# Will this change to a Trainium2 kernel pass its check?

The kernel runs 3 model parts in a row (gemma270, modernb, openelm) on the 8 cores of one Trainium2 chip. It is written with Tile and Bass and kept as a source tree under src/, which a build step joins into one file. The check builds it, runs it in the instruction-level simulator with the race detector on, and compares the outputs with a reference. The source before the change passes.

## The change

~~~diff
--- a/src/modernb/attend.py
+++ b/src/modernb/attend.py
@@ -22,10 +22,9 @@
         if a >= len(self.score_banks):
             pe.wait_ge(self.sem["exp"], a - len(self.score_banks) + 1)
         out = self.score_banks[a % len(self.score_banks)][:, 0:512]
-        for part in range(2):
-            pick = core.tile(f"m.keys{part}")[:, :, a, :].rearrange("p r (j i) -> p j r i", i=16)
-            pe.matmul(out[:, cols(part, 256)], core.tile("m.q")[:, a].rearrange("p s n -> p (s n)"), pick, start=part == 0, stop=False, skip_group_check=True)
-        pe.matmul(out, core.tile("ident")[:], core.tile("m.mask")[:], start=False, stop=True, skip_group_check=True).then_inc(self.sem["scores"], 1)
+        pick = core.tile("m.keys")[:, :, a, :].rearrange("p r (j i) -> p j r i", i=16)
+        pe.matmul(out, core.tile("m.q")[:, a].rearrange("p s n -> p (s n)"), pick, start=True, stop=False)
+        pe.matmul(out, core.tile("ident")[:], core.tile("m.mask")[:], start=False, stop=True).then_inc(self.sem["scores"], 1)
     def top(self, a):
         v = self.core.nc.vector
         v.wait_ge(self.sem["scores"], a + 1)
@@ -67,7 +66,7 @@
             pe.wait_ge(self.sem["act_out"], a - 1)
             pe.wait_ge(self.sem["dve_out"], a - 1)
         for j in range(KEY_TILES):
-            done = pe.matmul(self.mix_banks[a % 2][:, 0:P], self.core.tile(f"m.vals{j // 2}")[:, j % 2, cols(a)], self.pt[a % 2][:, j, :], start=j == 0, stop=j == KEY_TILES - 1)
+            done = pe.matmul(self.mix_banks[a % 2][:, 0:P], self.core.tile("m.vals")[:, j, cols(a)], self.pt[a % 2][:, j, :], start=j == 0, stop=j == KEY_TILES - 1)
         done.then_inc(self.sem["mixed"], 1)
     def out(self, a, half):
         nc, rows = self.core.nc, slice(64 * half, 64 * half + 64)
@@ -76,7 +75,7 @@
         op(self.core.tile("m.mix")[rows, a, :], self.mix_banks[a % 2][rows, rows]).then_inc(self.sem[sem], 1)
     def run(self):
         core, sem = self.core, self.sem
-        tiles = [core.tile(t) for t in ("m.q", "m.keys0", "m.keys1", "m.mask", "m.vals0", "m.vals1", "m.mix", "ident")]
+        tiles = [core.tile(t) for t in ("m.q", "m.keys", "m.mask", "m.vals", "m.mix", "ident")]
         done = {(sem[k], PAIRS // 2 if k.endswith("copy") else PAIRS): [] for k in SIGNALS}
         work = [*self.score_banks, *self.turn_banks, *self.mix_banks, *self.p, *self.pt, self.tops, self.totals, self.invs]
         done[(sem["act_out"], PAIRS)] = done[(sem["dve_out"], PAIRS)] = tiles + work
--- a/src/modernb/config.py
+++ b/src/modernb/config.py
@@ -1,5 +1,4 @@
 TOKENS = 64
-HALF = 32
 DIM = 768
 DIM_TILES = 6
 PAIRS = 6
--- a/src/modernb/plan.py
+++ b/src/modernb/plan.py
@@ -1,10 +1,10 @@
 from src.common.arena import Buf
 from src.common.hw import BF16, F32, I32
 from src.common.stream import rows_of
-from src.modernb.config import DIM_TILES, HALF, HIDDEN_TILES, TOKENS
+from src.modernb.config import DIM_TILES, HIDDEN_TILES, TOKENS
 def buffers():
     n = TOKENS
-    b = [
+    return [
         Buf("m.turn_rows", [2, 4, 32], BF16, "late", "late", parts=n),
         Buf("m.turn_raw", [2, 32], BF16, "load", "late", parts=n),
         Buf("m.cos", [n], F32, "late", "m.qkv"),
@@ -15,23 +15,18 @@
         Buf("m.x", [DIM_TILES, n], BF16, "g1.postA", "m.out"),
         Buf("m.x1", [DIM_TILES, n], F32, "m.out", "m.ffn"),
         Buf("m.xb", [DIM_TILES, n], BF16, "m.out", "m.out"),
-        Buf("m.h", [DIM_TILES, n], BF16, "g1.postA", "m.qkv"),
+        Buf("m.h", [DIM_TILES, n], BF16, "m.qkv", "m.qkv"),
+        Buf("m.k", [DIM_TILES, n], BF16, "m.qkv", "m.att"),
+        Buf("m.v", [768], BF16, "m.qkv", "m.att", parts=n),
         Buf("m.q", [DIM_TILES, 2, n], BF16, "g1.postA", "m.att"),
+        Buf("m.keys", [8, DIM_TILES, n], BF16, "g1.ffnB", "m.att"),
+        Buf("m.vals", [4, 768], BF16, "g1.ffnB", "m.att"),
         Buf("m.mix", [DIM_TILES, n], BF16, "m.att", "m.out"),
         Buf("m.h2", [DIM_TILES, n], BF16, "m.out", "m.ffn"),
         Buf("m.hid", [HIDDEN_TILES, n], BF16, "m.ffn", "m.ffn"),
         Buf("m.y", [DIM_TILES, n], BF16, "m.ffn", "end"),
         Buf("m.y_rows", [768], BF16, "m.ffn", "end", parts=n),
     ]
-    for part in range(2):
-        first = "m.qkv" if part else "g1.postA"
-        b += [
-            Buf(f"m.k{part}", [DIM_TILES, HALF], BF16, first, "m.att"),
-            Buf(f"m.v{part}", [768], BF16, first, "m.att", parts=HALF),
-            Buf(f"m.keys{part}", [8, DIM_TILES, HALF], BF16, "g1.attB", "m.att"),
-            Buf(f"m.vals{part}", [2, 768], BF16, "g1.attB", "m.att"),
-        ]
-    return b
 def weights(ins):
     w = lambda name: ins[f"modernb_{name}"][:, :]
     return [
--- a/src/modernb/qkv.py
+++ b/src/modernb/qkv.py
@@ -4,51 +4,48 @@
 from src.common.hw import ACT, ALU, BF16, F32, P
 from src.common.matmul import chain, cols, project
 from src.common.order import as_written
-from src.modernb.config import DIM_TILES, G_A, HALF, TOKENS
+from src.modernb.config import DIM_TILES, G_A, TOKENS
 from src.modernb.norm import layer_norm
-def cut_of(part):
-    return slice(part * HALF, (part + 1) * HALF)
-def exchange(core, part):
-    return Exchange(core, [core.tile(f"m.{t}{part}") for t in ("keys", "vals")], 2)
+def exchange(core):
+    return Exchange(core, [core.tile("m.keys"), core.tile("m.vals")], 2)
 def take(core, g, engine):
     last = min(g.first + g.size, 2 * TOKENS)
     src = core.tile("g.x" + g.tag)[:, :, 0 : last - g.first].rearrange("p k (i s) -> p k i s", s=2)[:, :, :, 1]
     dst = core.tile("m.x")[:, :, g.first // 2 : last // 2]
     engine.tensor_copy(dst[:, 0:5, :], src)
     engine.tensor_copy(dst[:, 5, :], src[:, 0, :])
-def turned(core, banks, weight, h, part, scale):
+def turned(core, banks, weight, h, scale):
     nc = core.nc
-    shape = [P, DIM_TILES, HALF]
-    ps = view(core.arena.bank(banks[0], [DIM_TILES * HALF]), DIM_TILES, HALF)
+    shape = [P, DIM_TILES, TOKENS]
+    ps = view(core.arena.bank(banks[0], [DIM_TILES * TOKENS]), DIM_TILES, TOKENS)
     for o in range(DIM_TILES):
         project(core, ps[:, o, :], weight, cols(o), h, DIM_TILES)
     x = core.tmp("m_raw", shape, BF16)
     nc.scalar.activation(x[:], ps, ACT.Copy, scale=scale)
     a, b = core.tmp("work_a", shape, F32), core.tmp("work_b", shape, F32)
-    spread = lambda t: core.tile(t)[:, cut_of(part)].unsqueeze(1).to_broadcast(shape)
+    spread = lambda t: core.tile(t)[:].unsqueeze(1).to_broadcast(shape)
     nc.vector.tensor_tensor(a[:], x[:], spread("m.cos"), ALU.mult)
     ps, done = rope.rotated(core, banks[1], x[:].rearrange("p k n -> p (k n)"))
-    nc.vector.tensor_tensor(b[:], ps.rearrange("p (k n) -> p k n", n=HALF), spread("m.sin"), ALU.mult)
+    nc.vector.tensor_tensor(b[:], ps.rearrange("p (k n) -> p k n", n=TOKENS), spread("m.sin"), ALU.mult)
     return a, b, done
-def keys_values(core, part, ex, banks, gap):
+def keys_values(core, ex, banks):
     nc, w = core.nc, core.stream
-    x, h = (core.tile(t)[:, :, cut_of(part)] for t in ("m.x", "m.h"))
-    k, v, keys, vals = (core.tile(f"m.{t}{part}") for t in ("k", "v", "keys", "vals"))
+    x, h, k, v, keys, vals = (core.tile("m." + t) for t in ("x", "h", "k", "v", "keys", "vals"))
     with as_written(core, "PE"):
-        layer_norm(core, h, x, x, G_A, banks[0:2], gap)
-        a, b, _ = turned(core, banks[1:3], w["m.w_k"], h, part, 1.0)
+        layer_norm(core, h[:], x[:], x[:], G_A, banks[0:2])
+        a, b, _ = turned(core, banks[1:3], w["m.w_k"], h, 1.0)
         nc.vector.tensor_tensor(k[:], a[:], b[:], ALU.add)
         ex.gather(keys[:].rearrange("p r k n -> p r (k n)"), k[:].rearrange("p k n -> p (k n)"), "R p f -> S p R f", keys)
         for half in range(2):
             ps, out = core.arena.bank(banks[half], [384]), slice(384 * half, 384 * half + 384)
-            chain(core, ps[0:HALF, 0:384], [(h[:, d, :], w["m.w_v"][:, d, out]) for d in range(DIM_TILES)])
-            nc.scalar.copy(v[:, out], ps[0:HALF, 0:384])
+            chain(core, ps[0:TOKENS, 0:384], [(h[:, d, :], w["m.w_v"][:, d, out]) for d in range(DIM_TILES)])
+            nc.scalar.copy(v[:, out], ps[0:TOKENS, 0:384])
         ex.gather(vals[:], v[:], "R (j i) e -> S (R i) j e", vals, i=16)
-def queries(core, part, banks):
+def queries(core, banks):
     with as_written(core, "PE"):
-        a, b, matmul = turned(core, banks, core.stream["m.w_q"], core.tile("m.h")[:, :, cut_of(part)], part, 0.125)
+        a, b, matmul = turned(core, banks, core.stream["m.w_q"], core.tile("m.h"), 0.125)
     for head in range(2):
         rows = slice(64 * head, 64 * head + 64)
-        done = core.nc.vector.tensor_tensor(core.tile("m.q")[rows, :, head, cut_of(part)], a[rows], b[rows], ALU.add)
+        done = core.nc.vector.tensor_tensor(core.tile("m.q")[rows, :, head, :], a[rows], b[rows], ALU.add)
     return matmul, done
 
--- a/src/schedule.py
+++ b/src/schedule.py
@@ -110,15 +110,11 @@
         g_attend.attend(core, 1, B)
         m_qkv.take(core, A, core.nc.gpsimd)
         core.nc.gpsimd.memset(core.tile("m.q")[:], 0.0)
-        ex = m_qkv.exchange(core, 0)
-        m_qkv.keys_values(core, 0, ex, (3, 3, 3), gap=0)
-        ex.close()
         g_project.project_out(core, 1, B)
-        _, done = m_qkv.queries(core, 0, (3, 3))
         g_output.send(core, A, (3, 3))
-    ex = m_qkv.exchange(core, 1)
+    ex = m_qkv.exchange(core)
     core.stream.release("g1.w_o")
-    ffn = Ffn(core, 1, B, [done])
+    ffn = Ffn(core, 1, B)
     core.stream.release(*g_plan.gated_weights(1))
     with behind(core, *ffn.end):
         ffn.add()
@@ -127,15 +123,15 @@
 def modernb(core, ex):
     weights = o_plan.weights(core.ins)
     core.stream.queue(weights[:1])
-    m_qkv.keys_values(core, 1, ex, (6, 5, 4), gap=1600)
+    m_qkv.keys_values(core, ex, (6, 5, 4))
     ex.close()
-    last = m_qkv.queries(core, 1, (6, 5))
+    last = m_qkv.queries(core, (6, 5))
     core.stream.release("m.w_k", "m.w_v", "m.w_q")
     with behind(core, *last):
         for n in range(5):
             o_cache.key_columns(core, n)
     core.stream.release("o.k_past")
-    core.stream.hold(core.tile("m.keys1"), core.tile("m.vals1"))
+    core.stream.hold(core.tile("m.keys"), core.tile("m.vals"))
     core.stream.queue([*weights[1:3], *o_plan.cache(core)[1:], *weights[3:]])
     m_attend.attend(core)
     m_project.project_out(core)
~~~

## Review

The diff merges two halves of keys and values into one exchange and drops the first half from src/schedule.py. This look asks which phases stand before the hunks at lines 110 to 124 and 127 to 141.

~~~text
$ cat -n src/schedule.py | sed -n '1,80p'
1	from src.common import consts, core as core_module
2	from src.common.arena import Arena, Buf
3	from src.common.hw import BF16, F32
4	from src.common.order import as_written, behind
5	from src.common.stream import Stream
6	from src.gemma270 import attend as g_attend, config as g_config, load as g_load, output as g_output, plan as g_plan, project as g_project, qkv as g_qkv
7	from src.gemma270.config import A, B
8	from src.gemma270.ffn import Ffn
9	from src.modernb import attend as m_attend, config as m_config, ffn as m_ffn, load as m_load, output as m_output, plan as m_plan, project as m_project, qkv as m_qkv
10	from src.openelm import attend as o_attend, cache as o_cache, config as o_config, ffn as o_ffn, output as o_output, plan as o_plan, project as o_project, qkv as o_qkv
11	STAGES = ["load"] + g_plan.STAGES[:2] + ["late"] + g_plan.STAGES[2:]
12	STAGES += ["o.cache", "m.qkv", "m.att", "m.out", "m.ffn", "o.qkv", "o.att", "o.out", "o.ffn", "end"]
13	def buffers():
14	    shared = [
15	        Buf("tables", [132], F32, "load", "late"),
16	        Buf("gain_rows", [128], BF16, "load", "load", parts=18),
17	        Buf("gain_rows2", [128], BF16, "load", "late", parts=70),
18	        Buf("gains", [88], F32, "load", "end"),
19	        Buf("ident", [128], BF16, "load", "end"),
20	        Buf("ones", [128], BF16, "load", "end"),
21	        Buf("zeros", [512], BF16, "load", "end"),
22	        Buf("head_ones", [128], BF16, "load", "end"),
23	        Buf("turn", [128], BF16, "late", "end"),
24	        Buf("owner", [4], BF16, "late", "end"),
25	        Buf("mine", [8], F32, "load", "end"),
26	        Buf("where", [2], F32, "load", "late"),
27	        Buf("eps", [8], F32, "load", "end"),
28	    ]
29	    return shared + g_plan.buffers() + m_plan.buffers() + o_plan.buffers()
30	def scale_gains(core, parts):
31	    g = core.tile("gains")
32	    for first, count, scale, shift in parts:
33	        consts.affine(core, g[:, first : first + count], g[:, first : first + count], scale, shift)
34	def begin(core):
35	    core.act.want("Exp")
36	    consts.make(core)
37	    g_load.key_positions(core)
38	    x, turn = g_load.loads(core)
39	    stream, nc = core.stream, core.nc
40	    gains = core.tile("gain_rows"), core.tile("gain_rows2")
41	    stream.aside(nc.scalar, "gains", gains[0], consts.gain_pieces(0, g_config.early_gains(core.ins)))
42	    rows = g_config.late_gains(core.ins) + m_config.gain_rows(core.ins) + o_config.gain_rows(core.ins)
43	    stream.aside(nc.scalar, "late_gains", gains[1], consts.gain_pieces(18, rows))
44	    consts.where(core)
45	    for name, load in (("angles", m_load.loads(core)), ("tables", consts.table_load(core)), ("mine", consts.mine_load(core))):
46	        stream.aside(nc.gpsimd, name, *load)
47	    weights = g_plan.weights(core.ins, 0)
48	    stream.queue([x, weights[0], turn, *weights[1:]])
49	    g_load.x_to_columns(core)
50	    consts.gain_columns(core, gains[0], 0, 18)
51	    root = 640.0**0.5
52	    scale_gains(core, [(g_config.G_A, 10, root, root), (g_config.G_KN, 4, 16.0, 0.0)])
53	    g_load.turns_to_columns(core)
54	def late_gains(core):
55	    consts.gain_columns(core, core.tile("gain_rows2"), 18, 88)
56	    root = 640.0**0.5
57	    scale_gains(core, [(g_config.G_A2, 30, root, root), (m_config.G_A, 24, 768.0**0.5, 0.0), (o_config.G_M, 12, 1536.0**0.5, 0.0), (o_config.G_KN, 1, 8.0, 0.0)])
58	def late_tables(core):
59	    consts.unpack_tables(core)
60	    m_load.key_positions(core)
61	    m_load.to_columns(core)
62	    m_load.mask(core)
63	def gemma(core):
64	    ex = g_qkv.exchange(core, 0)
65	    g_qkv.tables(core, 0, "k")
66	    g_qkv.keys_values(core, 0, A, ex)
67	    sent, matmul = g_qkv.keys_values(core, 0, B, ex)
68	    ex.close()
69	    core.stream.queue([*g_plan.weights(core.ins, 1), *m_plan.weights(core.ins), o_plan.cache(core)[0]])
70	    g_qkv.tables(core, 0, "q")
71	    with behind(core, matmul), as_written(core, "PE"):
72	        _, turned = g_qkv.queries(core, 0, A)
73	        last = g_qkv.queries(core, 0, B)
74	    core.stream.release("g0.w_k", "g0.w_v", "g0.w_q")
75	    with behind(core, turned, sent):
76	        g_load.mask(core)
77	    with behind(core, *last, sent):
78	        late_gains(core)
79	        late_tables(core)
80	    return second_layer(core, *first_layer(core))
~~~

Lines 11-12 form STAGES from g_plan.STAGES, with m.qkv after o.cache; where the half exchanges stood is still unseen here, lines 81 on being unread. This look asks, in the rest of src/schedule.py, what is live and what is released around the merged exchange.

~~~text
$ cat -n src/schedule.py | sed -n '80,159p'
80	    return second_layer(core, *first_layer(core))
81	def first_layer(core):
82	    g_attend.attend(core, 0, A)
83	    g_project.project_out(core, 0, A)
84	    ffn = Ffn(core, 0, A)
85	    with behind(core, *ffn.end):
86	        ffn.add(warm=False)
87	        g_attend.attend(core, 0, B)
88	    ex = g_qkv.exchange(core, 1)
89	    g_qkv.tables(core, 1)
90	    g_qkv.keys_values(core, 1, A, ex, gap=0)
91	    g_project.project_out(core, 0, B)
92	    core.stream.release("g0.w_o")
93	    _, turned = g_qkv.queries(core, 1, A)
94	    ffn = Ffn(core, 0, B, [turned])
95	    core.stream.release(*g_plan.gated_weights(0))
96	    return ffn, ex
97	def second_layer(core, before, ex):
98	    with behind(core, *before.end):
99	        before.add(warm=False)
100	        g_attend.attend(core, 1, A)
101	    g_qkv.keys_values(core, 1, B, ex, gap=0)
102	    ex.close()
103	    g_project.project_out(core, 1, A, warm=False)
104	    core.stream.hold(core.tile("g1.keysB"), core.tile("g1.valsB"))
105	    _, turned = g_qkv.queries(core, 1, B)
106	    core.stream.release("g1.w_k", "g1.w_v", "g1.w_q")
107	    ffn = Ffn(core, 1, A, [turned])
108	    with behind(core, *ffn.end):
109	        ffn.add(warm=False)
110	        g_attend.attend(core, 1, B)
111	        m_qkv.take(core, A, core.nc.gpsimd)
112	        core.nc.gpsimd.memset(core.tile("m.q")[:], 0.0)
113	        ex = m_qkv.exchange(core, 0)
114	        m_qkv.keys_values(core, 0, ex, (3, 3, 3), gap=0)
115	        ex.close()
116	        g_project.project_out(core, 1, B)
117	        _, done = m_qkv.queries(core, 0, (3, 3))
118	        g_output.send(core, A, (3, 3))
119	    ex = m_qkv.exchange(core, 1)
120	    core.stream.release("g1.w_o")
121	    ffn = Ffn(core, 1, B, [done])
122	    core.stream.release(*g_plan.gated_weights(1))
123	    with behind(core, *ffn.end):
124	        ffn.add()
125	        m_qkv.take(core, B, core.nc.vector)
126	    return ex
127	def modernb(core, ex):
128	    weights = o_plan.weights(core.ins)
129	    core.stream.queue(weights[:1])
130	    m_qkv.keys_values(core, 1, ex, (6, 5, 4), gap=1600)
131	    ex.close()
132	    last = m_qkv.queries(core, 1, (6, 5))
133	    core.stream.release("m.w_k", "m.w_v", "m.w_q")
134	    with behind(core, *last):
135	        for n in range(5):
136	            o_cache.key_columns(core, n)
137	    core.stream.release("o.k_past")
138	    core.stream.hold(core.tile("m.keys1"), core.tile("m.vals1"))
139	    core.stream.queue([*weights[1:3], *o_plan.cache(core)[1:], *weights[3:]])
140	    m_attend.attend(core)
141	    m_project.project_out(core)
142	    g_output.send(core, B, (5, 6))
143	    core.stream.release("m.w_o")
144	    o_cache.value_rows(core)
145	    core.stream.release("o.v_past")
146	    m_ffn.ffn(core)
147	    core.stream.release("m.w_gate", "m.w_up", "m.w_down")
148	def openelm(core):
149	    o_qkv.take(core)
150	    values = o_qkv.values(core, o_qkv.qkv(core))
151	    core.nc.gpsimd.memset(core.tile("o.q")[:], 0.0)
152	    o_qkv.place(core)
153	    for copy in values:
154	        core.nc.scalar.copy(*copy)
155	    o_attend.attend(core)
156	    core.nc.vector.memset(core.tile("o.parts")[:], 0.0)
157	    o_project.project_out(core)
158	    m_output.send(core)
159	    o_ffn.ffn(core)
~~~

Lines 11-12 of src/schedule.py take stage names from g_plan.STAGES, and the diff changes the first stage of m.keys, m.vals and m.h. This look asks the order of the g1 stages and which gemma tiles live in which of them.

~~~text
$ cat -n src/gemma270/plan.py | sed -n '1,75p'
1	from src.common.arena import Buf
2	from src.common.hw import BF16, F32, I32
3	from src.common.stream import rows_of
4	from src.gemma270.config import A, DIM_TILES, GROUPS, HIDDEN_TILES, LAYERS, TOKENS
5	STAGES = ["g0.preA", "g0.preB", "g0.attA", "g0.outA", "g0.ffnA", "g0.attB", "g0.postA", "g1.preA", "g0.outB", "g0.ffnB"]
6	STAGES += ["g1.attA", "g1.preB", "g1.outA", "g1.ffnA", "g1.attB", "g1.postA", "g1.outB", "g1.send", "g1.ffnB", "g1.postB"]
7	def buffers():
8	    n = TOKENS
9	    b = [
10	        Buf("g.x_rows", [2, 640], BF16, "load", "load", parts=80),
11	        Buf("g.turn_rows", [2, 2, 128], BF16, "load", "load", parts=80),
12	        Buf("g.cos", [n], F32, "load", "g1.preA"),
13	        Buf("g.sin", [n], F32, "load", "g1.preA"),
14	        Buf("g.key_pos", [256], I32, "load", "g0.preB"),
15	        Buf("g.mask", [256], BF16, "g0.preB", "g1.attB"),
16	    ]
17	    for g in GROUPS:
18	        b.append(Buf("g.x" + g.tag, [DIM_TILES, g.size], F32, "load", "g1.send" if g is A else "m.out"))
19	        first = "g1.send" if g is A else "m.out"
20	        b.append(Buf("g.y" + g.tag, [DIM_TILES, g.size], BF16, first, first))
21	        b.append(Buf("g.y_rows" + g.tag, [2, 640], BF16, first, "end", parts=g.size // 2))
22	    for i in range(LAYERS):
23	        for kind in ("qc", "qs", "kc", "ks"):
24	            b.append(Buf(f"g{i}.{kind}", [2, n], F32, f"g{i}.preA" if i == 0 else "g0.postA", f"g{i}.preB"))
25	        for g in GROUPS:
26	            s, t, m = f"g{i}.", g.tag, g.size
27	            early = "load" if i == 0 else "g0.ffnA"
28	            end = "attB" if g is A else "ffnB"
29	            b += [
30	                Buf(s + "h" + t, [DIM_TILES, m], BF16, s + "pre" + t, s + "pre" + ("B" if i == 0 else t)),
31	                Buf(s + "k" + t, [2, m], BF16, s + "pre" + t, s + "att" + t),
32	                Buf(s + "v" + t, [256], BF16, s + "pre" + t, s + "att" + t, parts=m),
33	                Buf(s + "q" + t, [2, g.blocks, 4, 32], BF16, s + "pre" + t, s + "att" + t),
34	                Buf(s + "qsq" + t, [2, g.blocks, 4, 32], BF16, s + "pre" + t, s + "att" + t),
35	                Buf(s + "rq" + t, [g.blocks], F32, s + "att" + t, s + "att" + t),
36	                Buf(s + "keys" + t, [8, 2, m], BF16, early, s + "attB"),
37	                Buf(s + "vals" + t, [g.key_tiles, 256], BF16, early, s + "attB"),
38	                Buf(s + "mix" + t, [2, 4, m], BF16, s + "att" + t, s + "out" + t),
39	                Buf(s + "h2" + t, [DIM_TILES, m], BF16, s + "out" + t, s + end),
40	                Buf(s + "r2" + t, [m], F32, s + "out" + t, s + end),
41	                Buf(s + "eps2" + t, [m], F32, s + "out" + t, f"g{i}.postA" if g is A else "g1.postB" if i else "g1.preB"),
42	                Buf(s + "hid" + t, [HIDDEN_TILES, m], BF16, s + "ffn" + t, s + end),
43	            ]
44	    return b
45	def weights(ins, i):
46	    w = lambda name: ins[f"gemma270_{name}"][i]
47	    s = f"g{i}."
48	    loads = [
49	        (s + "w_k", rows_of(w("w_k"), 5), [5, 256]),
50	        (s + "w_v", rows_of(w("w_v"), 5), [5, 256]),
51	        (s + "w_q", rows_of(w("w_q"), 5), [5, 1024]),
52	        (s + "w_o", rows_of(w("w_o"), 8), [8, 640]),
53	    ]
54	    for c in range(4):
55	        cols = slice(512 * c, 512 * c + 512)
56	        loads.append((f"{s}w_gate{c}", rows_of(w("w_gate")[:, cols], 5), [5, 512]))
57	        loads.append((f"{s}w_up{c}", rows_of(w("w_up")[:, cols], 5), [5, 512]))
58	        loads.append((f"{s}w_down{c}", rows_of(w("w_down")[cols, :], 4), [4, 640]))
59	    return loads
60	def gated_weights(i):
61	    return [f"g{i}.w_{kind}{c}" for c in range(4) for kind in ("gate", "up", "down")]
~~~

src/modernb/plan.py takes Buf from src.common.arena, and the diff alters the first stage of several buffers. This look asks how the arena turns stages into byte offsets.

~~~text
$ cat -n src/common/arena.py | sed -n '1,80p'
1	from src.common.hw import BANK_BYTES, BANK_F32, BF16, F32, P, width
2	SBUF_BYTES = 207 * 1024
3	SCRATCH_BYTES = 27 * 1024 + 512
4	class Buf:
5	    def __init__(self, name, shape, dtype, first, last, parts=P):
6	        self.name, self.shape, self.dtype, self.first, self.last, self.parts = name, list(shape), dtype, first, last, parts
7	        size = width(dtype)
8	        for n in shape:
9	            size *= n
10	        self.bytes = -(-size // 32) * 32
11	        self.offset = None
12	def lay_out(bufs, stages):
13	    order = {s: i for i, s in enumerate(stages)}
14	    top, done = 0, []
15	    for b in sorted(bufs, key=lambda b: -b.bytes):
16	        lo, hi = order[b.first], order[b.last]
17	        assert lo <= hi, b.name
18	        near = sorted((d for d in done if order[d.first] <= hi and order[d.last] >= lo), key=lambda d: d.offset)
19	        at = 0
20	        for d in near:
21	            if at + b.bytes <= d.offset:
22	                break
23	            at = max(at, d.offset + d.bytes)
24	        b.offset = at
25	        done.append(b)
26	        top = max(top, at + b.bytes)
27	    return top
28	class Arena:
29	    def __init__(self, tc, stack, bufs, stages):
30	        self.bufs = {b.name: b for b in bufs}
31	        assert len(self.bufs) == len(bufs)
32	        self.fixed = lay_out(bufs, stages)
33	        self.ring_bytes = (SBUF_BYTES - SCRATCH_BYTES - self.fixed) // 64 * 64
34	        assert self.ring_bytes > 0
35	        self.sbuf = stack.enter_context(tc.sbuf_pool(name="arena", bufs=1))
36	        self.psum = stack.enter_context(tc.psum_pool(name="banks", bufs=1))
37	        self.at = 0
38	        self.count = 0
39	        self.tiles = {}
40	    def tile(self, name):
41	        if name not in self.tiles:
42	            b = self.bufs[name]
43	            self.tiles[name] = self.sbuf.tile([b.parts, *b.shape], b.dtype, name=f"a_{b.name}", tag=f"a_{b.name}", offset=b.offset)
44	        return self.tiles[name]
45	    def chunk(self, name, shape, dtype=BF16, parts=P):
46	        at, self.at = self.last_chunk = self.next_chunk(shape, dtype)
47	        return self.sbuf.tile([parts, *shape], dtype, name=f"w_{name}", tag=f"w_{name}", offset=self.fixed + at)
48	    def next_chunk(self, shape, dtype=BF16):
49	        size = width(dtype)
50	        for n in shape:
51	            size *= n
52	        size = -(-size // 64) * 64
53	        at = self.at if self.at + size <= self.ring_bytes else 0
54	        return at, at + size
55	    def bank(self, first, shape, dtype=F32, parts=P):
56	        size = width(dtype)
57	        for n in shape:
58	            size *= n
59	        banks = -(-size // BANK_BYTES)
60	        assert first + banks <= 8
61	        self.count += 1
62	        whole = self.psum.tile([P, banks * BANK_F32 * 4 // width(dtype)], dtype, name=f"b{first}_{self.count}", tag=f"b{first}_{self.count}", offset=first * BANK_BYTES)
63	        return whole
64	def view(tile, *dims, parts=P, start=0):
65	    n = 1
66	    for d in dims:
67	        n *= d
68	    flat = tile[0:parts, start : start + n]
69	    if len(dims) == 1:
70	        return flat
71	    names = "abcd"[: len(dims)]
72	    return flat.rearrange(f"p ({' '.join(names)}) -> p {' '.join(names)}", **dict(zip(names, dims)))
~~~

The plan puts g1.keysA, g1.keysB, g1.valsA and g1.valsB live to g1.attB, while m.keys now starts at g1.ffnB; lay_out allows both the same bytes. Peers write m.keys remotely. This look asks where Exchange is defined and used.

~~~text
$ grep -rnE 'class Exchange|Exchange\(|\.gather\(|\.close\(\)|def (exchange|behind|hold|as_written|layer_norm|tmp)|HALF|(keys|vals|k|v)[01]\b|\{part\}|work_a|m_raw' src
src/modernb/norm.py:4:def layer_norm(core, out, x, xb, first_gain, banks, gap=1600):
src/modernb/config.py:2:HALF = 32
src/modernb/plan.py:4:from src.modernb.config import DIM_TILES, HALF, HIDDEN_TILES, TOKENS
src/modernb/plan.py:29:            Buf(f"m.k{part}", [DIM_TILES, HALF], BF16, first, "m.att"),
src/modernb/plan.py:30:            Buf(f"m.v{part}", [768], BF16, first, "m.att", parts=HALF),
src/modernb/plan.py:31:            Buf(f"m.keys{part}", [8, DIM_TILES, HALF], BF16, "g1.attB", "m.att"),
src/modernb/plan.py:32:            Buf(f"m.vals{part}", [2, 768], BF16, "g1.attB", "m.att"),
src/modernb/attend.py:26:            pick = core.tile(f"m.keys{part}")[:, :, a, :].rearrange("p r (j i) -> p j r i", i=16)
src/modernb/attend.py:79:        tiles = [core.tile(t) for t in ("m.q", "m.keys0", "m.keys1", "m.mask", "m.vals0", "m.vals1", "m.mix", "ident")]
src/modernb/qkv.py:7:from src.modernb.config import DIM_TILES, G_A, HALF, TOKENS
src/modernb/qkv.py:10:    return slice(part * HALF, (part + 1) * HALF)
src/modernb/qkv.py:11:def exchange(core, part):
src/modernb/qkv.py:12:    return Exchange(core, [core.tile(f"m.{t}{part}") for t in ("keys", "vals")], 2)
src/modernb/qkv.py:21:    shape = [P, DIM_TILES, HALF]
src/modernb/qkv.py:22:    ps = view(core.arena.bank(banks[0], [DIM_TILES * HALF]), DIM_TILES, HALF)
src/modernb/qkv.py:25:    x = core.tmp("m_raw", shape, BF16)
src/modernb/qkv.py:27:    a, b = core.tmp("work_a", shape, F32), core.tmp("work_b", shape, F32)
src/modernb/qkv.py:31:    nc.vector.tensor_tensor(b[:], ps.rearrange("p (k n) -> p k n", n=HALF), spread("m.sin"), ALU.mult)
src/modernb/qkv.py:36:    k, v, keys, vals = (core.tile(f"m.{t}{part}") for t in ("k", "v", "keys", "vals"))
src/modernb/qkv.py:41:        ex.gather(keys[:].rearrange("p r k n -> p r (k n)"), k[:].rearrange("p k n -> p (k n)"), "R p f -> S p R f", keys)
src/modernb/qkv.py:44:            chain(core, ps[0:HALF, 0:384], [(h[:, d, :], w["m.w_v"][:, d, out]) for d in range(DIM_TILES)])
src/modernb/qkv.py:45:            nc.scalar.copy(v[:, out], ps[0:HALF, 0:384])
src/modernb/qkv.py:46:        ex.gather(vals[:], v[:], "R (j i) e -> S (R i) j e", vals, i=16)
src/schedule.py:68:    ex.close()
src/schedule.py:102:    ex.close()
src/schedule.py:115:        ex.close()
src/schedule.py:131:    ex.close()
src/schedule.py:138:    core.stream.hold(core.tile("m.keys1"), core.tile("m.vals1"))
src/common/core.py:15:    def tmp(self, tag, shape, dtype, bufs=2):
src/common/stream.py:46:    def hold(self, *tiles):
src/common/order.py:10:def as_written(core, *engines):
src/common/order.py:14:def behind(core, *earlier):
src/common/rope.py:7:    a = core.tmp("work_a", [P, 2, n], F32)
src/common/rope.py:18:    a = core.tmp("work_a", [P, heads, 2, n], F32)
src/common/exchange.py:3:class Exchange:
src/common/exchange.py:15:        self.stack.close()
src/common/norms.py:29:    z = core.tmp("work_a", [P, *shape], F32)
src/gemma270/project.py:18:    z = core.tmp("work_a", shape, F32)
src/gemma270/qkv.py:15:def exchange(core, i):
src/gemma270/qkv.py:16:    return Exchange(core, [core.tile(f"g{i}.{t}{g.tag}") for g in GROUPS for t in ("keys", "vals")], 4)
(49 lines in all)
~~~

The grep placed Exchange in src/common/exchange.py at line 3; src/gemma270/qkv.py:15-16 builds it over all four g tiles. This look asks how Exchange learns that every peer's destination tiles are free and how it counts arrivals.

~~~text
$ cat -n src/common/exchange.py | sed -n '1,70p'
1	from contextlib import ExitStack
2	from src.common.hw import ALL_CORES
3	class Exchange:
4	    def __init__(self, core, outs, sems):
5	        self.stack = ExitStack()
6	        self.cc = self.stack.enter_context(core.tc.collective(replica_groups=ALL_CORES, shared_outs=[o[:] for o in outs], sems=sems))
7	        self.slot = 0
8	    def gather(self, dst, src, pattern, whole, **sizes):
9	        sem = self.cc.sems[self.slot]
10	        self.slot += 1
11	        inc = self.cc.remote_dma_broadcast_einops(dst, src, remote_sem=sem, repeat=pattern, sizes=sizes or None)
12	        self.cc.wait_inc(sem, inc, acquire=[whole[:]])
13	        return self.cc.last_trigger
14	    def close(self):
15	        self.stack.close()
~~~

The grep named core.tmp at src/common/core.py:15, and the diff doubles the shapes given to m_raw, work_a and work_b. This look asks how core.tmp takes scratch for those tags.

~~~text
$ cat -n src/common/core.py | sed -n '1,60p'
1	from src.common.acttable import ActTable
2	from src.common.gated import Gated
3	from src.common.warm import Warm
4	class Core:
5	    def __init__(self, tc, ins, outs, arena, scratch):
6	        self.tc, self.nc, self.ins, self.outs, self.arena, self.scratch = tc, tc.nc, ins, outs, arena, scratch
7	        self.pid = tc.nc.sync.partition_id()
8	        self.pool_pid = tc.nc.gpsimd.partition_id()
9	        self.columns = {}
10	        self.act = ActTable(self)
11	        self.warm = Warm(self)
12	        self.gated = Gated(self)
13	    def tile(self, name):
14	        return self.arena.tile(name)
15	    def tmp(self, tag, shape, dtype, bufs=2):
16	        return self.scratch.tile(list(shape), dtype, name=tag, tag=tag, bufs=bufs)
17	    def eps(self, value):
18	        if value not in self.columns:
19	            self.columns[value] = len(self.columns)
20	            at = self.columns[value]
21	            self.nc.vector.memset(self.tile("eps")[:, at : at + 1], value)
22	        at = self.columns[value]
23	        return self.tile("eps")[:, at : at + 1]
24	    def gain_block(self, first, tiles, n):
25	        return self.tile("gains")[:, first : first + tiles].unsqueeze(2).to_broadcast([128, tiles, n])
26	    def gain(self, row):
27	        return self.tile("gains")[:, row : row + 1]
~~~

The grep named src/modernb/attend.py:26 and 79 as lines with the half tiles. This look asks, in the unchanged lines, how p, pt and vals order the keys, so that the merged layout can be compared with the old one.

~~~text
$ cat -n src/modernb/attend.py | sed -n '1,80p'
1	from src.common.arena import view
2	from src.common.hw import ACT, ALU, AX, BF16, F32, P
3	from src.common.matmul import cols
4	from src.common.order import after
5	from src.modernb.config import KEY_TILES, PAIRS
6	SCORE_BANKS, TURN_BANKS, MIX_BANKS = (0, 1, 2), (3, 4), (5, 6)
7	SIGNALS = ("scores", "top", "exp", "inverse", "scaled", "turned", "act_copy", "dve_copy", "mixed", "act_out", "dve_out")
8	class Attention:
9	    def __init__(self, core):
10	        self.core = core
11	        self.sem = {k: core.tc.alloc_semaphore(f"attend_{k}") for k in SIGNALS}
12	        banks = lambda numbers, n, dtype=F32: [core.arena.bank(b, [n], dtype) for b in numbers]
13	        self.score_banks, self.mix_banks = banks(SCORE_BANKS, 512), banks(MIX_BANKS, P)
14	        self.turn_banks = banks(TURN_BANKS, 512, BF16)
15	        self.p = [core.tmp("probs", [P, 512], BF16) for _ in range(2)]
16	        self.pt = [core.tmp("turned", [P, KEY_TILES, P], BF16) for _ in range(2)]
17	        self.tops, self.totals, self.invs = (core.tmp(t, [P, PAIRS], F32, 1) for t in ("m_tops", "m_totals", "m_invs"))
18	    def copied(self, engine, a):
19	        engine.wait_ge(self.sem["dve_copy" if a % 2 else "act_copy"], a // 2 + 1)
20	    def scores(self, a):
21	        pe, core = self.core.nc.tensor, self.core
22	        if a >= len(self.score_banks):
23	            pe.wait_ge(self.sem["exp"], a - len(self.score_banks) + 1)
24	        out = self.score_banks[a % len(self.score_banks)][:, 0:512]
25	        for part in range(2):
26	            pick = core.tile(f"m.keys{part}")[:, :, a, :].rearrange("p r (j i) -> p j r i", i=16)
27	            pe.matmul(out[:, cols(part, 256)], core.tile("m.q")[:, a].rearrange("p s n -> p (s n)"), pick, start=part == 0, stop=False, skip_group_check=True)
28	        pe.matmul(out, core.tile("ident")[:], core.tile("m.mask")[:], start=False, stop=True, skip_group_check=True).then_inc(self.sem["scores"], 1)
29	    def top(self, a):
30	        v = self.core.nc.vector
31	        v.wait_ge(self.sem["scores"], a + 1)
32	        out = self.tops[:, a : a + 1]
33	        v.tensor_reduce(out, self.score_banks[a % 3][:, 0:512], AX.X, ALU.max, negate=True).then_inc(self.sem["top"], 1)
34	    def exponentials(self, a):
35	        act = self.core.nc.scalar
36	        act.wait_ge(self.sem["top"], a + 1)
37	        if a >= 2:
38	            act.wait_ge(self.sem["turned"], a - 1)
39	        column = slice(a, a + 1)
40	        act.activation(self.p[a % 2][:], self.score_banks[a % 3][:, 0:512], ACT.Exp, bias=self.tops[:, column], accum_out=self.totals[:, column]).then_inc(self.sem["exp"], 1)
41	    def normalize(self, a):
42	        v, column = self.core.nc.vector, slice(a, a + 1)
43	        v.wait_ge(self.sem["exp"], a + 1)
44	        v.reciprocal(self.invs[:, column], self.totals[:, column]).then_inc(self.sem["inverse"], 1)
45	        v.wait_ge(self.sem["inverse"], a + 1)
46	        v.tensor_scalar(self.p[a % 2][:], self.p[a % 2][:], self.invs[:, column], None, ALU.mult).then_inc(self.sem["scaled"], 1)
47	    def turn(self, a):
48	        pe = self.core.nc.tensor
49	        pe.wait_ge(self.sem["scaled"], a + 1)
50	        if a >= 2:
51	            self.copied(pe, a - 2)
52	        out = view(self.turn_banks[a % 2], KEY_TILES, P)
53	        for j in range(KEY_TILES):
54	            done = pe.transpose(out[:, j, :], self.p[a % 2][:, cols(j)], self.core.tile("ident")[:])
55	        done.then_inc(self.sem["turned"], 1)
56	    def copy(self, a):
57	        nc = self.core.nc
58	        engine, op, sem = (nc.vector, nc.vector.tensor_copy, "dve_copy") if a % 2 else (nc.scalar, nc.scalar.copy, "act_copy")
59	        engine.wait_ge(self.sem["turned"], a + 1)
60	        if a >= 2:
61	            engine.wait_ge(self.sem["mixed"], a - 1)
62	        op(self.pt[a % 2][:], view(self.turn_banks[a % 2], KEY_TILES, P)).then_inc(self.sem[sem], 1)
63	    def mix(self, a):
64	        pe = self.core.nc.tensor
65	        self.copied(pe, a)
66	        if a >= 2:
67	            pe.wait_ge(self.sem["act_out"], a - 1)
68	            pe.wait_ge(self.sem["dve_out"], a - 1)
69	        for j in range(KEY_TILES):
70	            done = pe.matmul(self.mix_banks[a % 2][:, 0:P], self.core.tile(f"m.vals{j // 2}")[:, j % 2, cols(a)], self.pt[a % 2][:, j, :], start=j == 0, stop=j == KEY_TILES - 1)
71	        done.then_inc(self.sem["mixed"], 1)
72	    def out(self, a, half):
73	        nc, rows = self.core.nc, slice(64 * half, 64 * half + 64)
74	        engine, op, sem = (nc.vector, nc.vector.tensor_copy, "dve_out") if half else (nc.scalar, nc.scalar.copy, "act_out")
75	        engine.wait_ge(self.sem["mixed"], a + 1)
76	        op(self.core.tile("m.mix")[rows, a, :], self.mix_banks[a % 2][rows, rows]).then_inc(self.sem[sem], 1)
77	    def run(self):
78	        core, sem = self.core, self.sem
79	        tiles = [core.tile(t) for t in ("m.q", "m.keys0", "m.keys1", "m.mask", "m.vals0", "m.vals1", "m.mix", "ident")]
80	        done = {(sem[k], PAIRS // 2 if k.endswith("copy") else PAIRS): [] for k in SIGNALS}
~~~

Exchange passes m.keys and m.vals as shared_outs to tc.collective; exchange.py itself shows no readiness handshake. Open hazards: bytes under m.keys still live on a slow core, scratch growth, and an opening that blocks. This look asks where collective defines its opening.

~~~text
$ grep -rnE 'shared_outs|def collective|class .*[Cc]ollective' lib/concourse
(library or docs, not printed)
~~~

The grep pointed to lib/concourse/tile.py, the class at line 603 with an example at 671 and the shared_outs field at 692. This look asks what the opening waits for locally and from peers before they may write m.keys and m.vals.

~~~text
$ cat -n lib/concourse/tile.py | sed -n '603,680p'
(library or docs, not printed)
~~~

The class text puts the ready signal on the Pool queue, in program order with later collectives on the same barrier semaphores; it does not show the release of overlapped tiles. The scratch question remains: m_raw, work_a and work_b double. This look asks which tags and shapes share scratch.

~~~text
$ grep -rnE 'tmp\(|SCRATCH_BYTES|^(TOKENS|A|B|A, B|GROUPS|DIM_TILES) ?=|shape = \[' src
src/modernb/norm.py:6:    shape = [P, DIM_TILES, n]
src/modernb/norm.py:9:    c = core.tmp("work_b", shape, F32)
src/modernb/config.py:1:TOKENS = 64
src/modernb/config.py:4:DIM_TILES = 6
src/modernb/attend.py:15:        self.p = [core.tmp("probs", [P, 512], BF16) for _ in range(2)]
src/modernb/attend.py:16:        self.pt = [core.tmp("turned", [P, KEY_TILES, P], BF16) for _ in range(2)]
src/modernb/attend.py:17:        self.tops, self.totals, self.invs = (core.tmp(t, [P, PAIRS], F32, 1) for t in ("m_tops", "m_totals", "m_invs"))
src/modernb/qkv.py:21:    shape = [P, DIM_TILES, HALF]
src/modernb/qkv.py:25:    x = core.tmp("m_raw", shape, BF16)
src/modernb/qkv.py:27:    a, b = core.tmp("work_a", shape, F32), core.tmp("work_b", shape, F32)
src/common/arena.py:3:SCRATCH_BYTES = 27 * 1024 + 512
src/common/arena.py:33:        self.ring_bytes = (SBUF_BYTES - SCRATCH_BYTES - self.fixed) // 64 * 64
src/common/core.py:15:    def tmp(self, tag, shape, dtype, bufs=2):
src/common/gated.py:19:        acts = [core.tmp("act", [P, most, n], BF16) for _ in range(2)]
src/common/gated.py:20:        gates = [core.tmp("gate", [P, most, n], F32) for _ in range(2)] if r is not None else []
src/common/rope.py:7:    a = core.tmp("work_a", [P, 2, n], F32)
src/common/rope.py:8:    b = core.tmp("work_b", [P, 2, n], F32)
src/common/rope.py:17:    shape = [P, heads, n]
src/common/rope.py:18:    a = core.tmp("work_a", [P, heads, 2, n], F32)
src/common/rope.py:19:    b = core.tmp("work_b", [P, heads, 2, n], F32)
src/common/softmax.py:4:    tops = core.tmp("tops", [P, 4], F32, 3)
src/common/softmax.py:12:    shift = core.tmp("shift", [P, 1], F32, 3)[0:rows]
src/common/softmax.py:23:    totals = core.tmp("totals", [P, 4], F32, 3)
src/common/softmax.py:24:    inv = core.tmp("inv", [P, 1], F32, 3)
src/common/norms.py:9:    log = core.tmp("rstd_ln", [P, size], F32, bufs)
src/common/norms.py:11:        out = core.tmp(tag, [P, size], F32, bufs)
src/common/norms.py:20:    sq = core.tmp(tag, [P, *shape], BF16)
src/common/norms.py:29:    z = core.tmp("work_a", [P, *shape], F32)
src/gemma270/config.py:2:DIM_TILES = 5
src/gemma270/config.py:8:TOKENS = 160
src/gemma270/config.py:19:A = Group("A", 0, 64, 4, scores=(4, 5), turn=(0, 1), mix=6, out=3, sums=3, queries=(6,))
src/gemma270/config.py:20:B = Group("B", 64, 96, 2, scores=(4, 5, 6, 7), turn=(0, 1), mix=2, out=2, sums=1, queries=(6, 2))
src/gemma270/config.py:21:GROUPS = (A, B)
src/gemma270/project.py:13:    shape = [P, DIM_TILES, n]
src/gemma270/project.py:18:    z = core.tmp("work_a", shape, F32)
src/gemma270/attend.py:32:    pt = core.tmp("turned", [P, 10, P], BF16)
src/gemma270/attend.py:59:        p = core.tmp("probs", [P, 1280], BF16)
src/openelm/config.py:3:DIM_TILES = 12
src/openelm/project.py:10:    shape = [P, DIM_TILES, SEQS]
src/openelm/project.py:22:    t = core.tmp("o_scaled2", shape, F32)
(44 lines in all)
~~~

The grep showed gemma tags probs at 1280 and work_a over heads, wider than the new [P, 6, 64] shapes, but printed no total, so m_raw's growth stays open. The larger hazard is a peer's early write. This look asks, around the shared_outs field at lib/concourse/tile.py:692, what the ready signal releases.

~~~text
$ cat -n lib/concourse/tile.py | sed -n '681,760p'
(library or docs, not printed)
~~~

Those lines give an entry barrier whose wait the transfer verbs attach once per basic block; they do not print how that signal waits for overlapped tiles, so that part stays likely. The scratch total was not shown either. Does the check bear out that the merged exchange is ordered?

## Verdict

1. The change replaces two 32-token exchanges by one of 64 tokens, opened at src/schedule.py:119 before Ffn(core, 1, B). m.keys and m.vals now start at g1.ffnB instead of g1.attB.
2. Shared bytes: lay_out (src/common/arena.py:18) lets m.keys take bytes of tiles ending at g1.attB to g1.send, such as g1.keysA or g1.hidA. g1.h2B, r2B and hidB last to g1.ffnB and eps2B to g1.postB, so they cannot overlap it. Attention B, project_out and send stand before line 119. m.h, m.k and m.v start at m.qkv, after g1.postB.
3. Peer's early write, the heaviest risk: lib/concourse/tile.py has a ready signal, and a barrier_wait that the transfer verbs attach once per basic block. That the signal waits for overlapped local tiles is likely, not read.
4. Counts: two gathers use the two slots of sems=2, in order (src/common/exchange.py:9-10).
5. Layout: with i=16, 64 tokens give four j, and keys and values are both ordered j, r, i, as the two halves were. One start=True matmul covers 512 columns, and the mask is added after it.
6. Banks: 6 * 64 F32 is 1536 bytes, within one 512-column bank.
7. Open: the scratch total with m_raw doubled, and Ffn without [done]. src/schedule.py:84 already omits that argument, and the queries it named are gone. Neither is likely to fail. The kernel likely passes.

Forecast: passes.

## The check

~~~text
tile_stack_gemma270_modernb_openelm.py: 44 modules, 1645 lines
Relative error of output 0 in the simulator: 5.274e-03
Relative error of output 1 in the simulator: 6.055e-03
Relative error of output 2 in the simulator: 6.588e-03
1 passed
~~~

## What the pass rests on

The check passed with largest relative error 6.588e-03, but does not say why. The first stage g1.ffnB of m.keys and m.vals keeps them off tiles that Ffn B uses. This look asks the remaining modernb buffer sizes.

~~~text
$ cat -n src/modernb/plan.py | sed -n '1,60p'
1	from src.common.arena import Buf
2	from src.common.hw import BF16, F32, I32
3	from src.common.stream import rows_of
4	from src.modernb.config import DIM_TILES, HIDDEN_TILES, TOKENS
5	def buffers():
6	    n = TOKENS
7	    return [
8	        Buf("m.turn_rows", [2, 4, 32], BF16, "late", "late", parts=n),
9	        Buf("m.turn_raw", [2, 32], BF16, "load", "late", parts=n),
10	        Buf("m.cos", [n], F32, "late", "m.qkv"),
11	        Buf("m.sin", [n], F32, "late", "m.qkv"),
12	        Buf("m.key_pos", [512], I32, "late", "late"),
13	        Buf("m.gap", [512], F32, "late", "late"),
14	        Buf("m.mask", [512], BF16, "late", "m.att"),
15	        Buf("m.x", [DIM_TILES, n], BF16, "g1.postA", "m.out"),
16	        Buf("m.x1", [DIM_TILES, n], F32, "m.out", "m.ffn"),
17	        Buf("m.xb", [DIM_TILES, n], BF16, "m.out", "m.out"),
18	        Buf("m.h", [DIM_TILES, n], BF16, "m.qkv", "m.qkv"),
19	        Buf("m.k", [DIM_TILES, n], BF16, "m.qkv", "m.att"),
20	        Buf("m.v", [768], BF16, "m.qkv", "m.att", parts=n),
21	        Buf("m.q", [DIM_TILES, 2, n], BF16, "g1.postA", "m.att"),
22	        Buf("m.keys", [8, DIM_TILES, n], BF16, "g1.ffnB", "m.att"),
23	        Buf("m.vals", [4, 768], BF16, "g1.ffnB", "m.att"),
24	        Buf("m.mix", [DIM_TILES, n], BF16, "m.att", "m.out"),
25	        Buf("m.h2", [DIM_TILES, n], BF16, "m.out", "m.ffn"),
26	        Buf("m.hid", [HIDDEN_TILES, n], BF16, "m.ffn", "m.ffn"),
27	        Buf("m.y", [DIM_TILES, n], BF16, "m.ffn", "end"),
28	        Buf("m.y_rows", [768], BF16, "m.ffn", "end", parts=n),
29	    ]
30	def weights(ins):
31	    w = lambda name: ins[f"modernb_{name}"][:, :]
32	    return [
33	        ("m.w_k", rows_of(w("w_k"), 6), [6, 768]),
34	        ("m.w_v", rows_of(w("w_v"), 6), [6, 768]),
35	        ("m.w_q", rows_of(w("w_q"), 6), [6, 768]),
36	        ("m.w_o", rows_of(w("w_o"), 6), [6, 768]),
37	        ("m.w_gate", rows_of(w("w_gate"), 6), [6, 1152]),
38	        ("m.w_up", rows_of(w("w_up"), 6), [6, 1152]),
39	        ("m.w_down", rows_of(w("w_down"), 9), [9, 768]),
40	    ]
~~~

The sizes of the other models' buffers decide where lay_out places m.keys, since it sorts by bytes, and src/schedule.py:29 adds o_plan.buffers(). This look asks which Buf entries and sizes src/openelm declares, and over which stages.

~~~text
$ grep -rnE 'Buf\(|^[A-Z_]+ ?=|^[A-Z_, ]+ = ' src/openelm
src/openelm/config.py:1:SEQS = 3
src/openelm/config.py:2:DIM = 1536
src/openelm/config.py:3:DIM_TILES = 12
src/openelm/config.py:4:HALF_TILES = 6
src/openelm/config.py:5:HEAD = 64
src/openelm/config.py:6:EPS = 1e-6
src/openelm/config.py:7:PAST = 960
src/openelm/config.py:8:SLOTS = 8
src/openelm/config.py:9:KEY_PARTS = 120
src/openelm/config.py:10:COUPLES = 5
src/openelm/config.py:11:ROWS = 36
src/openelm/config.py:12:HIDDEN = (128, 128, 128, 64)
src/openelm/config.py:13:ALL_SEQS = 24
src/openelm/config.py:14:G_A, G_M, G_QN, G_KN, COS, SIN = 60, 72, 84, 85, 86, 87
src/openelm/plan.py:8:        Buf("o.keys", [COUPLES, PAST + 1], BF16, "o.cache", "o.att"),
src/openelm/plan.py:9:        Buf("o.vals", [COUPLES, 8, 128], BF16, "m.out", "o.att", parts=120),
src/openelm/plan.py:10:        Buf("o.x", [6, SEQS], F32, "o.qkv", "o.out"),
src/openelm/plan.py:11:        Buf("o.h", [DIM_TILES, SEQS], BF16, "o.qkv", "o.qkv"),
src/openelm/plan.py:12:        Buf("o.qk", [8, SEQS], BF16, "o.qkv", "o.att"),
src/openelm/plan.py:13:        Buf("o.q", [COUPLES * ROWS], BF16, "o.qkv", "o.att"),
src/openelm/plan.py:14:        Buf("o.v", [256], BF16, "o.qkv", "o.att", parts=SEQS),
src/openelm/plan.py:15:        Buf("o.p", [PAST + 1], BF16, "o.att", "o.att", parts=ROWS),
src/openelm/plan.py:16:        Buf("o.pt", [8, ROWS], BF16, "o.att", "o.att", parts=120),
src/openelm/plan.py:17:        Buf("o.pt_new", [ROWS], BF16, "o.att", "o.att", parts=SEQS),
src/openelm/plan.py:18:        Buf("o.mix_x", [4, SEQS], BF16, "o.att", "o.out"),
src/openelm/plan.py:19:        Buf("o.mix_y", [4, SEQS], BF16, "o.att", "o.out", parts=64),
src/openelm/plan.py:20:        Buf("o.x2", [DIM_TILES * SEQS], F32, "o.out", "o.ffn"),
src/openelm/plan.py:21:        Buf("o.h2", [DIM_TILES * SEQS], BF16, "o.out", "o.ffn"),
src/openelm/plan.py:22:        Buf("o.x2_own", [DIM_TILES * ALL_SEQS], F32, "o.out", "o.ffn"),
src/openelm/plan.py:23:        Buf("o.h2_all", [8, DIM_TILES * SEQS], BF16, "o.out", "o.ffn"),
src/openelm/plan.py:24:        Buf("o.hid", [4, ALL_SEQS], BF16, "o.ffn", "o.ffn"),
src/openelm/plan.py:25:        Buf("o.part", [DIM_TILES * ALL_SEQS], BF16, "o.ffn", "end"),
src/openelm/plan.py:26:        Buf("o.parts", [8, DIM_TILES * ALL_SEQS], BF16, "o.out", "end"),
src/openelm/plan.py:27:        Buf("o.y", [DIM_TILES, ALL_SEQS], BF16, "end", "end"),
src/openelm/plan.py:28:        Buf("o.y_rows", [1536], BF16, "end", "end", parts=ALL_SEQS),
src/openelm/ffn.py:7:STEP = 2
src/openelm/ffn.py:8:RING, OUT_BANK = (4, 5), 3
src/openelm/cache.py:4:PAIRS = [((c, 0), (c, 1)) for c in range(3)] + [((0, 2), (1, 2)), ((2, 2),)]
~~~

Group sizes 64 and 96 were printed at src/gemma270/config.py:19-20, but HIDDEN_TILES and key_tiles were not. This look asks their values, which with the group sizes give the bytes of g1.hidB and g1.valsB.

~~~text
$ grep -rnE . src/gemma270/config.py
1:LAYERS = 2
2:DIM_TILES = 5
3:DIM = 640
4:HEADS = 4
5:HEAD = 256
6:HIDDEN_TILES = 16
7:EPS = 1e-6
8:TOKENS = 160
9:class Group:
10:    def __init__(self, tag, first, size, hidden_step, **banks):
11:        self.tag, self.first, self.size = tag, first, size
12:        self.cols = slice(first, first + size)
13:        self.blocks = size // 32
14:        self.first_block = first // 32
15:        self.key_tiles = size // 16
16:        self.hidden_step = hidden_step
17:        self.score_banks, self.turn_banks, self.mix_bank = banks["scores"], banks["turn"], banks["mix"]
18:        self.out_bank, self.sum_bank, self.query_banks = banks["out"], banks["sums"], banks["queries"]
19:A = Group("A", 0, 64, 4, scores=(4, 5), turn=(0, 1), mix=6, out=3, sums=3, queries=(6,))
20:B = Group("B", 64, 96, 2, scores=(4, 5, 6, 7), turn=(0, 1), mix=2, out=2, sums=1, queries=(6, 2))
21:GROUPS = (A, B)
22:HIDDEN_BANKS = (0, 1, 7)
23:KEY_BANK, VALUE_BANK = 4, 5
24:G_A, G_QN, G_KN, G_A2, G_M, G_M2 = 0, 10, 14, 18, 28, 38
25:def gain_row(ins, name, first, count):
26:    return ins[f"gemma270_{name}"].rearrange("l (k p) -> (l k) p", p=128), first, count, 1
27:def early_gains(ins):
28:    return [gain_row(ins, *x) for x in (("g_a", G_A, 10), ("g_kn", G_KN, 4), ("g_qn", G_QN, 4))]
29:def late_gains(ins):
30:    return [gain_row(ins, *x) for x in (("g_a2", G_A2, 10), ("g_m", G_M, 10), ("g_m2", G_M2, 10))]
~~~

HIDDEN_TILES is 16, so g1.hidB takes 16 * 96 * 2 = 3072 bytes; openelm's o.keys starts at o.cache and o.vals at m.out. Those sizes put m.keys at offset 0. This look asks what Tile does when tiles of a pool with explicit offsets overlap.

~~~text
$ grep -rnE 'offset=.*(overlap|release|wait)|explicit offset|(overlap|release).*(offset|tile slot)|waiting for tile slot|potentially conflicting' lib/concourse
(nothing)
~~~

That pattern found nothing in lib/concourse, so what Tile does with overlapping offsets is not shown. This look asks whether docs/ describe a tile placed over another that is still read later.

~~~text
$ grep -rnE 'overlap|offset=|deadlock|tile slot' docs
(library or docs, not printed)
~~~

Another guard is the acquire on the merged keys gather. If the arrivals of m.keys are announced for m.k instead, do the attention reads lose their order with the peers' writes?

In the merged exchange one gather in src/modernb/qkv.py fills m.keys for 64 tokens, and its last argument becomes acquire= in src/common/exchange.py:12. It makes the score matmuls of src/modernb/attend.py wait until the keys of the peers have landed. With k named instead, the values gather has its own slot and acquires m.vals, so the attention likely waits for that slot but not for the one of m.keys, and reads m.keys with no order after the peers' remote writes.

~~~diff
--- a/src/modernb/qkv.py
+++ b/src/modernb/qkv.py
@@ -35,7 +35,7 @@
         layer_norm(core, h[:], x[:], x[:], G_A, banks[0:2])
         a, b, _ = turned(core, banks[1:3], w["m.w_k"], h, 1.0)
         nc.vector.tensor_tensor(k[:], a[:], b[:], ALU.add)
-        ex.gather(keys[:].rearrange("p r k n -> p r (k n)"), k[:].rearrange("p k n -> p (k n)"), "R p f -> S p R f", keys)
+        ex.gather(keys[:].rearrange("p r k n -> p r (k n)"), k[:].rearrange("p k n -> p (k n)"), "R p f -> S p R f", k)
         for half in range(2):
             ps, out = core.arena.bank(banks[half], [384]), slice(384 * half, 384 * half + 384)
             chain(core, ps[0:TOKENS, 0:384], [(h[:, d, :], w["m.w_v"][:, d, out]) for d in range(DIM_TILES)])
~~~

Data race: the build likely accepts it, and the race detector likely reports a RaceCondition between a peer's remote write of m.keys and the score matmuls that read m.keys.

~~~text
tile_stack_gemma270_modernb_openelm.py: 44 modules, 1645 lines
E   concourse.bass_interp.WorkerRaceCondition: Worker process crashed during simulation: 1 (exit code 1), 5 (exit code 1), 7 (exit code 1), 8 (exit code 1)
E   Worker 1 raised bass_rust.RaceCondition: Multi-core race on a_m.keys_2950: prior op issued by core 0, current op issued by core 0 (detected on core 0)
E   READ(a_m.keys_2950) without proper synchronization with prior op WRITE(a_m.keys_2950) that updates collective_1_88 to 18, but this READ only waited on collective_1_88 >= 16.
E   Prior Instruction I-3434 :  PL RemoteDMABroadcastHostgenTriggerAnt wait:S[monotonic_255]>=R[Pool_monotonic_255_cnt] out=[dt.bfloat16@a_m.keys_2950_set:[[3072, 128], [1, 3072]]] in=[dt.bfloat16@a_m.k_3348_set:[[384, 128], [1, 384]]] contiguous_bytes=768 remote_sem=118 remote_sem_name=collective_1_88 local_sem_update=SyncUpdate(sync_type='semaphore', id=150, ant_name='DMAHOSTGEN2_88', update_mode='sem-add-imm', update_value=16, update_reg=None) src_stride_d=0 src_stride_i=262144 src_stride_j=0 dst_stride_s=768 dst_stride_i=262144 dst_stride_j=0 dim_i=128 dim_j=1 dst_shared=False cce=0 cce_dtype=0 replica_group_size=8 port_peer_only=False  layer=timed_kernel
E   Current Instruction I-3645 :  PE Matmult wait:S[DMAHOSTGEN1_88]>=64 out=[dt.float32@b0_135_3628_set:[[512, 128], [1, 512]]] in=[dt.bfloat16@a_m.keys_2950_set:[[3072, 128], [16, 4], [384, 8], [1, 16]], dt.bfloat16@a_m.q_2684_set:[[768, 128], [1, 128]]] start_tensor_calc=True stop_tensor_calc=False tile_size=(128, 128) tile_position=(0, 0)  layer=timed_kernel
E   Prior WRITE AP: PhysicalAccessPattern(ap=[[3072, 128], [1, 384]], offset=0, dtype=dt.bfloat16, dynamic_ap_info=None, memref='a_m.keys_2950', memsetref='a_m.keys_2950_set', shape_register=None, bass_ap=None)
E   Current READ AP: PhysicalAccessPattern(ap=[[3072, 128], [16, 4], [384, 8], [1, 16]], offset=0, dtype=dt.bfloat16, dynamic_ap_info=None, memref='a_m.keys_2950', memsetref='a_m.keys_2950_set', shape_register=None, bass_ap=None)
E   Shadow view of prior WRITE:1688
E   Shadow view of current READ:1691
E   Prior Instruction Traceback:
E     File "test_sim_stack_gemma270_modernb_openelm.py", line 1161, in test_tile_stack_gemma270_modernb_openelm
E       _rtest()
E     File "test_sim_stack_gemma270_modernb_openelm.py", line 867, in test_tile_stack_gemma270_modernb_openelm
E       _ret = tile_stack_gemma270_modernb_openelm_kernel(tc, ins, outs)
E     File "src/main.py:12, in tile_stack_gemma270_modernb_openelm_kernel
E       schedule__run(tc, stack, ins, outs)
E     File "src/schedule.py:164, in schedule__run
E       schedule__modernb(core, ex)
E     File "src/schedule.py:126, in schedule__modernb
E       modernb_qkv__keys_values(core, ex, (6, 5, 4))
E     File "src/modernb/qkv.py:38, in modernb_qkv__keys_values
E       ex.gather(keys[:].rearrange("p r k n -> p r (k n)"), k[:].rearrange("p k n -> p (k n)"), "R p f -> S p R f", k)
E     File "src/common/exchange.py:11, in gather
E       inc = self.cc.remote_dma_broadcast_einops(dst, src, remote_sem=sem, repeat=pattern, sizes=sizes or None)
E     File "concourse/tile.py", line 989, in remote_dma_broadcast_einops
E     File "concourse/bass.py", line 830, in remote_dma_broadcast_einops
E   Current Instruction Traceback:
E     File "test_sim_stack_gemma270_modernb_openelm.py", line 1161, in test_tile_stack_gemma270_modernb_openelm
E       _rtest()
E     File "test_sim_stack_gemma270_modernb_openelm.py", line 867, in test_tile_stack_gemma270_modernb_openelm
E       _ret = tile_stack_gemma270_modernb_openelm_kernel(tc, ins, outs)
E     File "src/main.py:12, in tile_stack_gemma270_modernb_openelm_kernel
E       schedule__run(tc, stack, ins, outs)
E     File "src/schedule.py:164, in schedule__run
E       schedule__modernb(core, ex)
E     File "src/schedule.py:136, in schedule__modernb
E       modernb_attend__attend(core)
E     File "src/modernb/attend.py:98, in modernb_attend__attend
...
E     File "src/modernb/attend.py:26, in scores
E       pe.matmul(out, core.tile("m.q")[:, a].rearrange("p s n -> p (s n)"), pick, start=True, stop=False)
E   caused by RuntimeError: in instruction I-3645: OpDebugInfo(OpDebugInfoData { op_name: None, tensorizer_id: None, filename: Some("tile_stack_gemma270_modernb_openelm.py"), lineno: Some(929), bass_funcname: Some("modernb_attend__Attention.scores"), kernel_name: Some("test_tile_stack_gemma270_modernb_openelm:timed_kernel"), 
E   (The other workers' errors are in this exception's `raised`, and on stderr.)
1 failed
~~~

## Why

In src/modernb/qkv.py the merged keys gather names m.keys, which src/common/exchange.py passes to wait_inc as acquire=, and that kernel passed. With m.k named there instead, the build was accepted and the run ended in a RaceCondition detected on core 0: the score matmul of src/modernb/attend.py:26 read m.keys having waited only for collective_1_88 >= 16, while the gather's write raises it to 18. That run isolates the acquire. The printed runs do not isolate the first stage g1.ffnB of m.keys and m.vals, the scratch size or the dropped [done].

In these runs, the kernel passed where the keys gathers acquired the key tiles they fill, and failed where the merged one acquired m.k instead.

Read before the verdict: src/schedule.py:1-80, src/schedule.py:80-159, src/gemma270/plan.py:1-75, src/common/arena.py:1-80, src/common/exchange.py:1-70, src/common/core.py:1-60, src/modernb/attend.py:1-80, lib/concourse/tile.py:603-680, lib/concourse/tile.py:681-760.
